# Will this change to a Trainium2 kernel pass its check?

The kernel runs 3 model parts in a row (nomic, lumina, bloom560) on the 8 cores of one Trainium2 chip. It is written with Tile and Bass and kept as a source tree under src/, which a build step joins into one file. The check builds it, runs it in the instruction-level simulator with the race detector on, and compares the outputs with a reference. The source before the change passes.

## The change

~~~diff
--- a/src/common/attention.py
+++ b/src/common/attention.py
@@ -7,13 +7,11 @@
 from src.common.sems import Count, Ring, Slot
 MAXROW = slice(64, 65)
 LAG = 2
-WIDE = (0, 2, 4)
-PRODUCTS = (6, 7)
 def constants(KT, QT, V):
     return [(KT[64:128, :, :], -1.0), (QT[64:128, :, :], 0.0), (V[:, :, :, 64:128], 1.0)]
 class Attention:
-    def __init__(self, core, name, small, region, sums_region, queries, unit, keys):
-        self.core, self.name, self.unit, self.keys = core, name, unit, keys
+    def __init__(self, core, name, small, region, sums_region, queries, unit, keys, firsts, products):
+        self.core, self.name, self.unit, self.keys, self.firsts, self.banks = core, name, unit, keys, firsts, products
         self.tiles, self.query_tiles = keys // 128, queries // 128
         self.parts = ceil(keys / (2 * BANK))
         self.width = keys // (2 * self.parts)
@@ -24,14 +22,16 @@
         self.scaled, self.exps, self.products = [], {}, {}
     def bind(self, KT, QT, V, dest):
         self.KT, self.QT, self.V, self.dest = KT, QT, V, dest
-    def guard(self, fork):
+    def guard(self, fork, ready):
         with fork.body():
+            for m in ready:
+                m.wait(self.core.nc.tensor)
             self._maxima()
     def _maxima(self):
         core, pe, v, act = self.core, self.core.nc.tensor, self.core.nc.vector, self.core.nc.scalar
         pes, dves, acts = (Count(core.tc, f"{self.name}_max_{eng}") for eng in ("pe", "dve", "act"))
-        wide, rows = core.banks.wide(*WIDE), Ring(Slot(core.banks.slot[b].view) for b in PRODUCTS)
-        for slot, b in zip(rows.slots, PRODUCTS):
+        wide, rows = core.banks.wide(*self.firsts), Ring(Slot(core.banks.slot[b].view) for b in self.banks)
+        for slot, b in zip(rows.slots, self.banks):
             slot.give(*core.banks.slot[b].owed)
         for h in range(3):
             for q in range(self.query_tiles):
@@ -56,12 +56,14 @@
                 out, in_ = self.QT[MAXROW, h, 128 * first:128 * last], bank[0:1, 0:128 * (last - first)]
                 slot.give(acts.by(act.activation(out, in_, mybir.ActivationFunctionType.Copy)))
         acts.mark().wait(pe)
-    def run(self, units, beside=()):
-        self.units, n = units, self.tiles // 2
+    def run(self, units, valued, beside=(), on_dve=(), late=((), ())):
+        self.units, self.valued, self.on_dve, n = units, valued, on_dve, self.tiles // 2
         steps = [(u, s) for u in range(len(units)) for s in range(n)]
-        self.wide = self.core.banks.wide(*WIDE)
+        self.wide = self.core.banks.wide(*self.firsts)
         for i in range(len(steps) + LAG + 2):
             if i < len(steps):
+                for m in late[1] if steps[i] == (late[0], 0) else ():
+                    m.wait(self.core.nc.tensor)
                 self._scores(*steps[i])
             if LAG <= i < len(steps) + LAG:
                 self._product(*steps[i - LAG])
@@ -87,9 +89,10 @@
     def _product(self, u, s):
         core, h = self.core, self.units[u][0]
         p, mark = self.exps.pop((u, s))
-        bank = core.banks.slot[PRODUCTS[u % 2]]
+        bank = core.banks.slot[self.banks[u % 2]]
         ps = (bank.view if s else bank.take(core.nc.tensor))[:, 0:self.unit]
-        mark.wait(core.nc.tensor)
+        for m in (*(() if u or s else self.valued), mark):
+            m.wait(core.nc.tensor)
         for b in range(2):
             kt = 2 * s + b
             inst = core.nc.tensor.matmul(ps, lhsT=self.V[:, kt, h, :], rhs=p.view[:, b, :], start=kt == 0, stop=kt == self.tiles - 1)
@@ -97,10 +100,14 @@
         p.give(self.products[u])
     def _normalize(self, u):
         core, v, (h, j) = self.core, self.core.nc.vector, self.units[u]
-        bank, done, w = core.banks.slot[PRODUCTS[u % 2]], self.products.pop(u), self.unit
-        sums = self.sums.take(core.nc.scalar)[:, :]
-        ln = core.on_act(sums, bank.view[64:128, 0:w], "Ln", (done,))
-        core.on_act(sums, sums, "Exp", (ln,), scale=-1.0).wait(v)
+        bank, done, w = core.banks.slot[self.banks[u % 2]], self.products.pop(u), self.unit
+        sums = self.sums.take(v if u in self.on_dve else core.nc.scalar)[:, :]
+        if u in self.on_dve:
+            done.wait(v)
+            core.dve.by(v.reciprocal(sums, bank.view[64:128, 0:w])).wait(v)
+        else:
+            ln = core.on_act(sums, bank.view[64:128, 0:w], "Ln", (done,))
+            core.on_act(sums, sums, "Exp", (ln,), scale=-1.0).wait(v)
         mark = core.dve.by(v.tensor_mul(self.dest(h, slice(w * j, w * (j + 1))), bank.view[0:64, 0:w], sums))
         bank.give(mark)
         self.sums.give(mark)
--- a/src/lumina/attention.py
+++ b/src/lumina/attention.py
@@ -7,13 +7,13 @@
     return after[0]
 def bound(core):
     t = core.t
-    att = Attention(core, "l_att", t["small"], t["l_att_at"], t["l_att_at"], T, UNIT, T)
+    att = Attention(core, "l_att", t["small"], t["l_att_at"], t["l_att_at"], T, UNIT, T, (6, 4, 0), (2, 3))
     def dest(h, cols):
         return t["l_mixA"][64 * h:64 * (h + 1), cols] if h < 2 else t["l_mixB"][:, cols]
     att.bind(t["l_KT"], t["l_QT"], t["l_V"], dest)
     return att
-UNITS = [(h, j) for j in (1, 0) for h in range(2)] + [(2, 1), (2, 0)]
-ORDER = (range(4, 8), range(8, 12), range(2, 4), range(2))
+UNITS = [(h, j) for j in range(2) for h in range(2)] + [(2, 1), (2, 0)]
+ORDER = (range(8, 12), range(4, 8), range(2, 4), range(2))
 def send(core, exchange, scaled):
     t = core.t
     def single(slots):
@@ -24,6 +24,6 @@
     def pair(slots):
         return lambda r: [(r ^ s, t["l_mixT"][:, s if s > 3 else 8 + s, :], t["l_mixA"][:, BLOCK * s:BLOCK * (s + 1)]) for s in slots]
     far, near = range(4, 8), range(4)
-    moves = pair(far), pair(near), single(far), single(near)
+    moves = pair(near), pair(far), single(far), single(near)
     return [exchange.post(f"l_mix{i}", m, [scaled[last]]) for i, (m, last) in enumerate(zip(moves, (1, 3, 4, 5)))]
 
--- a/src/lumina/flow.py
+++ b/src/lumina/flow.py
@@ -13,16 +13,18 @@
 from src.lumina.config import EARLY, FT, KD, UNIT
 def layer(core, exchange, own, near, far, y_came):
     pe, v = core.nc.tensor, core.nc.vector
-    rope = Rope(core, core.t["l_rope_at"], UNIT, "pairs", core.banks.ring(0, 4, 5), core.banks.ring(2), core.banks.ring(1))
-    vring, tiles = core.banks.ring(3, 6, 7), iter(range(8))
+    rope = Rope(core, core.t["l_rope_at"], UNIT, "pairs", core.banks.ring(0, 4, 5), core.banks.ring(2, 3), core.banks.ring(1))
+    vring, tiles, valued = core.banks.ring(6, 7), iter(range(8)), []
     att = l_att.bound(core)
     fork = Fork(core, core.t["l_bound"]["flag"][:, :], [core.l_bounded])
     jobs = [[l_qkv.job(core, kind, chunk) for kind in ("single", "keys", "queries")] for chunk in range(2)]
+    def value():
+        valued.append(l_qkv.value(core, vring, next(tiles)))
     def begin(chunk, first, *marks):
         for ms in (first, marks):
             for m in ms:
                 m.wait(pe)
-            l_qkv.value(core, vring, next(tiles))
+            value()
         rope.flush()
         for job in jobs[chunk]:
             rope.open(job)
@@ -30,26 +32,26 @@
     near[1].wait(pe)
     for job in jobs[0][:2]:
         rope.run(job)
-        l_qkv.value(core, vring, next(tiles))
+        value()
     rope.run(jobs[0][2])
     begin(1, [far[0]])
     far[1].wait(pe)
     for i, job in enumerate(jobs[1]):
         rope.run(job)
         if i < 2:
-            l_qkv.value(core, vring, next(tiles))
+            value()
+    keyed = core.dve.mark()
+    while len(valued) < 8:
+        value()
     turned = rope.flush()
-    for b in tiles:
-        l_qkv.value(core, vring, b)
-    turned.wait(pe)
     for m in far:
         m.wait(v)
-    core.l_padded.wait(pe)
-    core.act.mark().wait(pe)
+    for m in (core.l_padded, keyed):
+        m.wait(pe)
     b_cache.values(core, core.now())
-    att.guard(fork)
+    att.guard(fork, [turned])
     gates = [partial(l_out.gate, core, k) for ks in l_att.ORDER for k in ks]
-    scaled = att.run(l_att.UNITS, [[], *(gates[3 * i:3 * i + 3] for i in range(4))])
+    scaled = att.run(l_att.UNITS, valued, [[], *(gates[3 * i:3 * i + 3] for i in range(4))], late=(2, [turned]))
     arrived, attended = l_att.send(core, exchange, scaled), core.now()
     x2 = l_out.project(core, arrived)
     projected = core.pe.mark()
--- a/src/lumina/inputs.py
+++ b/src/lumina/inputs.py
@@ -21,7 +21,7 @@
 def out_projection(core, after):
     def load(rows, k, first):
         core.stream.load(f"l_wo{k}", core.t["l_wo"][rows, k, :], core.ins["lumina_w_o"][bass.ds(first, rows.stop - rows.start), :], after)
-    for k, s in enumerate((4, 5, 6, 7, 0, 1, 2, 3)):
+    for k, s in (*zip(range(4, 8), range(4)), *zip(range(4), range(4, 8))):
         load(slice(0, 128), 4 + k, xored(core.pid >> 1, s // 2) * 384 + ((core.pid + s % 2) & 1) * 192)
     for g in (2, 3, 0, 1):
         for i in range(2):
--- a/src/lumina/out_proj.py
+++ b/src/lumina/out_proj.py
@@ -3,6 +3,7 @@
 from src.common.norms import scaled, scales
 from src.lumina.attention import ORDER
 from src.lumina.config import BLOCK, D, EPS, KD, NEXT, QUARTER
+OUT, TURNED = (0, 1, 4, 5), (6, 7, 2, 3)
 def gate(core, k):
     wo, v = core.t["l_wo"], core.nc.vector
     core.stream.need(v, f"l_wo{k}")
@@ -10,7 +11,7 @@
 def project(core, arrived):
     t, pe, v = core.t, core.nc.tensor, core.nc.vector
     quarters = [slice(QUARTER * q, QUARTER * (q + 1)) for q in range(4)]
-    banks = [core.banks.slot[q].take(pe)[:, 0:QUARTER] for q in range(4)]
+    banks = [core.banks.slot[b].take(pe)[:, 0:QUARTER] for b in OUT]
     for q, ps in enumerate(banks):
         at = QUARTER * q % (D // 2)
         accumulate(core, ps, [(core.c["ident"], t["n_y_main"][:, at:at + QUARTER])], stop=False)
@@ -31,7 +32,8 @@
     for m in arrived:
         m.left.wait(core.nc.scalar)
     for q, ps in enumerate(banks):
-        core.banks.slot[q].give(*core.banks.slot[q].owed, core.on_act(core.t["l_x2"][:, QUARTER * q:QUARTER * (q + 1)], ps, "Copy"))
+        bank = core.banks.slot[OUT[q]]
+        bank.give(*bank.owed, core.on_act(core.t["l_x2"][:, QUARTER * q:QUARTER * (q + 1)], ps, "Copy"))
 def normalize(core, banks):
     t, pe, v = core.t, core.nc.tensor, core.nc.vector
     mo, flat = t["l_mo"][1], t["l_modT"][:, :, :].rearrange("p r m -> p (r m)")
@@ -40,8 +42,8 @@
     turned, n = [], KD // 4
     for q, x2 in enumerate(banks):
         mark = scaled(core, mo, 128, t["l_xn2"][:, QUARTER * q:QUARTER * (q + 1)], x2, moved, q % 2)
-        core.banks.slot[q].give(mark)
-        bank = core.banks.slot[4 + q]
+        core.banks.slot[OUT[q]].give(mark)
+        bank = core.banks.slot[TURNED[q]]
         ps = half_words(bank.take(pe))[:, 0:n * BLOCK].rearrange("p (k c) -> p k c", c=BLOCK)
         mark.wait(pe)
         turned.append((bank, ps, core.pe.by(transposes(core, [(ps[:, i, :], t["l_xn2"][:, 128 * (n * q + i):128 * (n * q + i + 1)]) for i in range(n)]))))
--- a/src/lumina/qkv.py
+++ b/src/lumina/qkv.py
@@ -25,5 +25,7 @@
     ps = bank.take(pe)[:, 0:64 * HEADS]
     accumulate(core, ps, [(t["l_xnT"][:, b, k, :], t["l_wf"][:, k, 384:576]) for k in range(KX)], stop=False)
     done = core.pe.by(accumulate(core, ps, [(t["l_ones"][:, :], t["l_vbias"][:, :])], start=False))
-    bank.give(copy_out(core, b % 2 or b > 3, t["l_V"][:, b, :, 0:64], ps.rearrange("p (h e) -> p h e", e=64), done))
+    mark = copy_out(core, b % 2 or b > 3, t["l_V"][:, b, :, 0:64], ps.rearrange("p (h e) -> p h e", e=64), done)
+    bank.give(mark)
+    return mark
 
--- a/src/nomic/attention.py
+++ b/src/nomic/attention.py
@@ -10,7 +10,7 @@
     return mark
 def bound(core):
     t = core.t
-    att = Attention(core, "n_att", t["n_att_at"], t["n_att_at"], t["n_sums_at"], OWN, UNIT, T)
+    att = Attention(core, "n_att", t["n_att_at"], t["n_att_at"], t["n_sums_at"], OWN, UNIT, T, (0, 2, 4), (6, 7))
     def dest(h, cols):
         return t["n_mixA"][64 * h:64 * (h + 1), cols] if h < 2 else t["n_mixB"][:, cols]
     att.bind(t["n_KT"], t["n_QT"], t["n_V"], dest)
--- a/src/nomic/bound.py
+++ b/src/nomic/bound.py
@@ -16,11 +16,11 @@
         mark = self.core.on_act(sq.view[:, :], ps, "Square")
         self.waiting.append((job.kinds, sq, mark))
         return mark
-    def sums(self):
+    def sums(self, but=0):
         core, pe = self.core, self.core.nc.tensor
         if self.at == {"q": 0, "k": KEYS}:
             self.bank.take(pe)
-        while self.waiting:
+        while len(self.waiting) > but:
             kinds, sq, mark = self.waiting.pop(0)
             mark.wait(pe)
             for first in PLACES:
--- a/src/nomic/flow.py
+++ b/src/nomic/flow.py
@@ -44,7 +44,6 @@
     came = prep.share_x(core, exchange, [core.dve.mark(), core.act.mark()])
     n_qkv.gather_single(core)
     ready = [prep.tables(core, side) for side in range(2)]
-    n_bound.stretch(core)
     bulk(core, came)
     lengths = n_bound.Lengths(core, core.t["n_squares_at"], core.banks.slot[4])
     rope = Rope(core, core.t["n_rope_at"], UNIT, "halves", core.banks.ring(0, 1), core.banks.ring(2), lengths=lengths)
@@ -65,13 +64,17 @@
     for i, job in enumerate(jobs[2:]):
         if i == 1:
             came.wait(pe)
-        lengths.sums()
+        if i == 0:
+            lengths.sums(1)
         rope.run(job, 1)
         if i == 0:
             prep.turn_tables(core, core.banks.ring(6, 7), 1, ready[1])
             core.act.mark().wait(v)
+        if i == 1:
+            n_bound.stretch(core)
         if i % 2 == 0:
             n_qkv.value(core, vring, next(tiles))
+        lengths.sums(1)
     n_qkv.value(core, vring, next(tiles))
     lengths.sums()
     longest = lengths.longest()
@@ -79,18 +82,17 @@
     n_qkv.value(core, vring, next(tiles))
     decided = n_bound.decide(core, core.banks.slot[6], [longest])
     for kt in tiles:
-        n_qkv.value(core, vring, kt)
+        valued = n_qkv.value(core, vring, kt)
     turned.wait(pe)
     came.left.wait(v)
     core.padded.wait(pe)
     fork = Fork(core, core.t["n_bound"]["flag"][:, :], [decided])
     free = [*core.now(), came.left]
     n_in.up(core, free)
+    small(core)
     l_in.modulation(core)
-    small(core)
-    core.act.mark().wait(pe)
-    att.guard(fork)
-    arrived = n_att.send(core, exchange, att.run(n_att.UNITS))
+    att.guard(fork, [])
+    arrived = n_att.send(core, exchange, att.run(n_att.UNITS, [valued], on_dve=range(5)))
     core.stream.quiet(arrived[-1])
     n_in.down(core, free)
     l_in.tables(core)
@@ -112,10 +114,10 @@
             core.l_bounded = l_bound.stretch(core)
             core.l_bounded.wait(v)
             core.l_spread = l_prep.spread(core)
-        if m == 9:
-            core.l_bounded = l_bound.decide(core, core.banks.slot[2], core.l_bounded)
         if m == 10:
             l_prep.turn(core, core.banks.ring(0, 1), core.l_spread)
+        if m == 11:
+            core.l_bounded = l_bound.decide(core, core.banks.slot[2], core.l_bounded)
     hid = n_ffn.hidden(core, marks, came, between)
     b_cache.load_keys(core, [core.pe.mark()])
     main_came = n_ffn.sibling(core, exchange, hid)
--- a/src/nomic/qkv.py
+++ b/src/nomic/qkv.py
@@ -30,5 +30,7 @@
     ps = bank.take(pe)[:, 0:64 * HEADS]
     side, at = kt // 5, 128 * (kt % 5)
     done = core.pe.by(accumulate(core, ps, [(t["n_xT"][:, side, k, at:at + 128], t["n_wqkv"][:, 2, k, :]) for k in range(KD)]))
-    bank.give(core.on_act(t["n_V"][:, kt, :, 0:64], ps.rearrange("p (h e) -> p h e", e=64), "Copy", (done,)))
+    mark = core.on_act(t["n_V"][:, kt, :, 0:64], ps.rearrange("p (h e) -> p h e", e=64), "Copy", (done,))
+    bank.give(mark)
+    return mark
 
~~~

## Review

Nothing has been read yet beyond the change itself, which moves PSUM banks, removes waits on the activation engine and reorders work in both attention layers. Which files make up src, so that the bank, mark and fork code can be found?

~~~text
$ wc -l src/*
     1 src/NAME
    97 src/bloom/attention.py
    40 src/bloom/cache.py
    14 src/bloom/config.py
    25 src/bloom/flow.py
    41 src/bloom/norm.py
    67 src/bloom/out.py
    49 src/bloom/plan.py
    28 src/bloom/qkv.py
   206 src/build.py
    25 src/common/arena.py
   107 src/common/attention.py
    24 src/common/banks.py
    32 src/common/bound.py
    51 src/common/consts.py
    46 src/common/core.py
    88 src/common/exchange.py
    18 src/common/fork.py
    67 src/common/glu.py
     3 src/common/heads.py
     7 src/common/layout.py
    14 src/common/mm.py
    38 src/common/norms.py
    42 src/common/params.py
    93 src/common/rope.py
    38 src/common/sems.py
     1 src/common/stages.py
    26 src/common/stream.py
    20 src/common/topology.py
    28 src/lumina/attention.py
    24 src/lumina/bound.py
    16 src/lumina/config.py
   102 src/lumina/ffn.py
    25 src/lumina/finish.py
    87 src/lumina/flow.py
    63 src/lumina/fold.py
    28 src/lumina/handover.py
    28 src/lumina/inputs.py
    27 src/lumina/mod.py
    86 src/lumina/out_proj.py
    76 src/lumina/plan.py
    23 src/lumina/prep.py
    28 src/lumina/qkv.py
     8 src/main.py
    26 src/nomic/attention.py
    50 src/nomic/bound.py
    16 src/nomic/config.py
    58 src/nomic/ffn.py
    25 src/nomic/finish.py
   152 src/nomic/flow.py
    45 src/nomic/inputs.py
    70 src/nomic/out_proj.py
    58 src/nomic/plan.py
    41 src/nomic/prep.py
    33 src/nomic/qkv.py
    52 src/schedule.py
  2583 total
~~~

The listing showed 2583 lines in total, with common/attention.py at 107 lines. How does the shared Attention class order its score, product and normalize steps, and which waits stand in each, before the change?

~~~text
$ cat -n src/common/attention.py | sed -n '1,80p'
1	from math import ceil
2	from concourse import mybir
3	from src.common.banks import BANK
4	from src.common.bound import SCALE
5	from src.common.core import BF16, F32
6	from src.common.mm import accumulate
7	from src.common.sems import Count, Ring, Slot
8	MAXROW = slice(64, 65)
9	LAG = 2
10	WIDE = (0, 2, 4)
11	PRODUCTS = (6, 7)
12	def constants(KT, QT, V):
13	    return [(KT[64:128, :, :], -1.0), (QT[64:128, :, :], 0.0), (V[:, :, :, 64:128], 1.0)]
14	class Attention:
15	    def __init__(self, core, name, small, region, sums_region, queries, unit, keys):
16	        self.core, self.name, self.unit, self.keys = core, name, unit, keys
17	        self.tiles, self.query_tiles = keys // 128, queries // 128
18	        self.parts = ceil(keys / (2 * BANK))
19	        self.width = keys // (2 * self.parts)
20	        self.part = small.take(f"{name}_part", [128, 3, self.query_tiles, self.parts], F32)
21	        self.top = small.take(f"{name}_top", [128, 3, self.query_tiles], BF16)
22	        self.probs = Ring(Slot(region.take(f"{name}_p{i}", [128, 2, unit], BF16)) for i in range(4))
23	        self.sums = Slot(sums_region.take(f"{name}_sums", [64, unit], F32))
24	        self.scaled, self.exps, self.products = [], {}, {}
25	    def bind(self, KT, QT, V, dest):
26	        self.KT, self.QT, self.V, self.dest = KT, QT, V, dest
27	    def guard(self, fork):
28	        with fork.body():
29	            self._maxima()
30	    def _maxima(self):
31	        core, pe, v, act = self.core, self.core.nc.tensor, self.core.nc.vector, self.core.nc.scalar
32	        pes, dves, acts = (Count(core.tc, f"{self.name}_max_{eng}") for eng in ("pe", "dve", "act"))
33	        wide, rows = core.banks.wide(*WIDE), Ring(Slot(core.banks.slot[b].view) for b in PRODUCTS)
34	        for slot, b in zip(rows.slots, PRODUCTS):
35	            slot.give(*core.banks.slot[b].owed)
36	        for h in range(3):
37	            for q in range(self.query_tiles):
38	                for p in range(self.parts):
39	                    slot = wide.next()
40	                    pair = slot.take(pe)
41	                    for b in range(2):
42	                        at = (2 * p + b) * self.width
43	                        inst = accumulate(core, pair[:, b, 0:self.width], [(self.QT[:, h, 128 * q:128 * (q + 1)], self.KT[:, h, at:at + self.width])])
44	                    pes.by(inst).wait(v)
45	                    slot.give(dves.by(v.tensor_reduce(self.part[:, h, q, p:p + 1], pair[:, :, 0:self.width], mybir.AxisListType.XY, mybir.AluOpType.max)))
46	            dves.mark().wait(v)
47	            dves.by(v.tensor_reduce(self.top[:, h, :], self.part[:, h, :, :], mybir.AxisListType.X, mybir.AluOpType.max)).wait(pe)
48	            for first in range(0, self.query_tiles, BANK // 128):
49	                last = min(first + BANK // 128, self.query_tiles)
50	                slot = rows.next()
51	                bank = slot.take(pe)
52	                for q in range(first, last):
53	                    at = 128 * (q - first)
54	                    inst = pe.matmul(bank[0:1, at:at + 128], lhsT=self.top[:, h, q:q + 1], rhs=core.c["ident"], start=True, stop=True)
55	                pes.by(inst).wait(act)
56	                out, in_ = self.QT[MAXROW, h, 128 * first:128 * last], bank[0:1, 0:128 * (last - first)]
57	                slot.give(acts.by(act.activation(out, in_, mybir.ActivationFunctionType.Copy)))
58	        acts.mark().wait(pe)
59	    def run(self, units, beside=()):
60	        self.units, n = units, self.tiles // 2
61	        steps = [(u, s) for u in range(len(units)) for s in range(n)]
62	        self.wide = self.core.banks.wide(*WIDE)
63	        for i in range(len(steps) + LAG + 2):
64	            if i < len(steps):
65	                self._scores(*steps[i])
66	            if LAG <= i < len(steps) + LAG:
67	                self._product(*steps[i - LAG])
68	            u, s = divmod(i - LAG - 1, n)
69	            if s == n - 1 and u >= 0:
70	                self._normalize(u)
71	                for f in beside[u] if u < len(beside) else ():
72	                    f()
73	        self.core.banks.unwide(self.wide)
74	        return self.scaled
75	    def _scores(self, u, s):
76	        core, (h, j) = self.core, self.units[u]
77	        slot = self.wide.next()
78	        pair = slot.take(core.nc.tensor)
79	        for b in range(2):
80	            kt = 2 * s + b
~~~

The listing gave lumina/flow.py as 87 lines, and the change edits its layer function. What does the whole lumina flow do around attention, and which marks does the tensor engine wait for there before the change?

~~~text
$ cat -n src/lumina/flow.py | sed -n '1,80p'
1	from functools import partial
2	from src.bloom import attention as b_att
3	from src.bloom import cache as b_cache
4	from src.bloom import flow as bloom
5	from src.bloom import out as b_out
6	from src.common.fork import Fork
7	from src.common.rope import Rope
8	from src.lumina import attention as l_att
9	from src.lumina import ffn as l_ffn
10	from src.lumina import finish as l_fin
11	from src.lumina import out_proj as l_out
12	from src.lumina import qkv as l_qkv
13	from src.lumina.config import EARLY, FT, KD, UNIT
14	def layer(core, exchange, own, near, far, y_came):
15	    pe, v = core.nc.tensor, core.nc.vector
16	    rope = Rope(core, core.t["l_rope_at"], UNIT, "pairs", core.banks.ring(0, 4, 5), core.banks.ring(2), core.banks.ring(1))
17	    vring, tiles = core.banks.ring(3, 6, 7), iter(range(8))
18	    att = l_att.bound(core)
19	    fork = Fork(core, core.t["l_bound"]["flag"][:, :], [core.l_bounded])
20	    jobs = [[l_qkv.job(core, kind, chunk) for kind in ("single", "keys", "queries")] for chunk in range(2)]
21	    def begin(chunk, first, *marks):
22	        for ms in (first, marks):
23	            for m in ms:
24	                m.wait(pe)
25	            l_qkv.value(core, vring, next(tiles))
26	        rope.flush()
27	        for job in jobs[chunk]:
28	            rope.open(job)
29	    begin(0, own, near[0])
30	    near[1].wait(pe)
31	    for job in jobs[0][:2]:
32	        rope.run(job)
33	        l_qkv.value(core, vring, next(tiles))
34	    rope.run(jobs[0][2])
35	    begin(1, [far[0]])
36	    far[1].wait(pe)
37	    for i, job in enumerate(jobs[1]):
38	        rope.run(job)
39	        if i < 2:
40	            l_qkv.value(core, vring, next(tiles))
41	    turned = rope.flush()
42	    for b in tiles:
43	        l_qkv.value(core, vring, b)
44	    turned.wait(pe)
45	    for m in far:
46	        m.wait(v)
47	    core.l_padded.wait(pe)
48	    core.act.mark().wait(pe)
49	    b_cache.values(core, core.now())
50	    att.guard(fork)
51	    gates = [partial(l_out.gate, core, k) for ks in l_att.ORDER for k in ks]
52	    scaled = att.run(l_att.UNITS, [[], *(gates[3 * i:3 * i + 3] for i in range(4))])
53	    arrived, attended = l_att.send(core, exchange, scaled), core.now()
54	    x2 = l_out.project(core, arrived)
55	    projected = core.pe.mark()
56	    core.stream.quiet(*arrived)
57	    b_cache.up(core, attended)
58	    b_cache.down(core, [projected, y_came.left])
59	    marks = l_out.normalize(core, x2)
60	    came, next_came = l_out.share(core, exchange, marks)
61	    l_out.keep(core, arrived, x2)
62	    joined = l_out.join(core, came, next_came)
63	    b_att.prepare(core)
64	    core.stream.quiet(came, next_came)
65	    core.l_units.load(3, [projected])
66	    b_att.loads(core)
67	    b_cache.projections(core, [*core.now(), y_came.left])
68	    l_ffn.start(core)
69	    l_ffn.first(core, core.l_units, marks, came, next_came)
70	    x2_came = l_out.share_x2(core, exchange)
71	    joined.wait(pe)
72	    l_ffn.hidden(core, core.l_units, range(2, EARLY))
73	    parts_came = l_ffn.early(core, exchange, core.dve.mark())
74	    core.stream.quiet(parts_came)
75	    core.l_units.load(2)
76	    steps = bloom.layer(core, exchange, parts_came, x2_came)
77	    between = lambda: next(steps, None)
78	    hid = l_ffn.hidden(core, core.l_units, range(6, FT), between)
79	    hid.wait(pe)
80	    states, pieces = [], len(l_ffn.PIECES)
~~~

The lines showed that lumina/flow.py 48 holds the wait of the tensor engine on the activation mark that the change deletes. What do the rest of Attention, from _scores to the end, wait for and record?

~~~text
$ cat -n src/common/attention.py | sed -n '75,107p'
75	    def _scores(self, u, s):
76	        core, (h, j) = self.core, self.units[u]
77	        slot = self.wide.next()
78	        pair = slot.take(core.nc.tensor)
79	        for b in range(2):
80	            kt = 2 * s + b
81	            inst = accumulate(core, pair[:, b, 0:self.unit], [(self.KT[:, h, 128 * kt:128 * (kt + 1)], self.QT[:, h, self.unit * j:self.unit * (j + 1)])])
82	        p, done = self.probs.next(), core.pe.by(inst)
83	        p.take(core.nc.scalar)
84	        mark = core.on_act(p.view[:, :, :], pair[:, :, 0:self.unit], "Exp", (done,), scale=SCALE)
85	        slot.give(mark)
86	        self.exps[u, s] = p, mark
87	    def _product(self, u, s):
88	        core, h = self.core, self.units[u][0]
89	        p, mark = self.exps.pop((u, s))
90	        bank = core.banks.slot[PRODUCTS[u % 2]]
91	        ps = (bank.view if s else bank.take(core.nc.tensor))[:, 0:self.unit]
92	        mark.wait(core.nc.tensor)
93	        for b in range(2):
94	            kt = 2 * s + b
95	            inst = core.nc.tensor.matmul(ps, lhsT=self.V[:, kt, h, :], rhs=p.view[:, b, :], start=kt == 0, stop=kt == self.tiles - 1)
96	        self.products[u] = core.pe.by(inst)
97	        p.give(self.products[u])
98	    def _normalize(self, u):
99	        core, v, (h, j) = self.core, self.core.nc.vector, self.units[u]
100	        bank, done, w = core.banks.slot[PRODUCTS[u % 2]], self.products.pop(u), self.unit
101	        sums = self.sums.take(core.nc.scalar)[:, :]
102	        ln = core.on_act(sums, bank.view[64:128, 0:w], "Ln", (done,))
103	        core.on_act(sums, sums, "Exp", (ln,), scale=-1.0).wait(v)
104	        mark = core.dve.by(v.tensor_mul(self.dest(h, slice(w * j, w * (j + 1))), bank.view[0:64, 0:w], sums))
105	        bank.give(mark)
106	        self.sums.give(mark)
107	        self.scaled.append(mark)
~~~

The lines showed _scores waiting through slot.take and _product through bank.take and the exp mark. How do Count, Slot, Ring and marks in sems.py turn into waits?

~~~text
$ cat -n src/common/sems.py | sed -n '1,38p'
1	class Mark:
2	    def __init__(self, count, n):
3	        self.count, self.n = count, n
4	    def wait(self, eng):
5	        self.count.wait(eng, self.n)
6	class Count:
7	    every = []
8	    def __init__(self, tc, name):
9	        self.name, self.sem, self.n, self.passed = name, tc.alloc_semaphore(name), 0, {}
10	        Count.every.append(self)
11	    def by(self, inst, step=1):
12	        inst.then_inc(self.sem, step)
13	        self.n += step
14	        return Mark(self, self.n)
15	    def mark(self):
16	        return Mark(self, self.n)
17	    def wait(self, eng, n):
18	        key = str(eng.engine)
19	        if n > self.passed.get(key, 0):
20	            eng.wait_ge(self.sem, n)
21	            self.passed[key] = n
22	class Slot:
23	    def __init__(self, view):
24	        self.view, self.owed = view, []
25	    def take(self, *engs):
26	        for mark in self.owed:
27	            for eng in engs:
28	                mark.wait(eng)
29	        return self.view
30	    def give(self, *marks):
31	        self.owed = list(marks)
32	class Ring:
33	    def __init__(self, slots):
34	        self.slots, self.turn = list(slots), 0
35	    def next(self):
36	        slot = self.slots[self.turn % len(self.slots)]
37	        self.turn += 1
38	        return slot
~~~

The attention lines use banks.wide, unwide and slot without their definition being printed. How does banks.py share what a bank still owes between single slots and wide pairs, and must a wide pair be free beforehand?

~~~text
$ cat -n src/common/banks.py | sed -n '1,24p'
1	from concourse import mybir
2	from src.common.sems import Ring, Slot
3	F32, BF16 = mybir.dt.float32, mybir.dt.bfloat16
4	BANK = 512
5	class Banks:
6	    def __init__(self, nc):
7	        self.all = nc.alloc_psum_tensor("psum_all", [128, 8 * BANK], F32)
8	        self.slot = [Slot(self.all[:, BANK * b:BANK * (b + 1)]) for b in range(8)]
9	    def ring(self, *numbers):
10	        return Ring([self.slot[b] for b in numbers])
11	    def wide(self, *firsts):
12	        ring = Ring([Slot(self.pair(b)) for b in firsts])
13	        ring.firsts = firsts
14	        for slot, b in zip(ring.slots, firsts):
15	            slot.give(*self.slot[b].owed, *self.slot[b + 1].owed)
16	        return ring
17	    def unwide(self, ring):
18	        for slot, b in zip(ring.slots, ring.firsts):
19	            self.slot[b].give(*slot.owed)
20	            self.slot[b + 1].give(*slot.owed)
21	    def pair(self, b):
22	        return self.all[:, BANK * b:BANK * (b + 2)].rearrange("p (b c) -> p b c", b=2)
23	def half_words(view):
24	    return view.bitcast(BF16)
~~~

The lumina flow builds a Rope with rings of banks, and the change gives it a second bank in its turned ring. Which bank rings does rope.py use in open, run and flush, and in which order?

~~~text
$ cat -n src/common/rope.py | sed -n '1,80p'
1	from src.common.core import BF16, F32
2	from src.common.mm import accumulate
3	from src.common.sems import Ring, Slot
4	class Job:
5	    def __init__(self, parts, cos, sin, dests, norm=None, kinds=""):
6	        self.parts, self.cos, self.sin, self.dests, self.norm, self.kinds = parts, cos, sin, dests, norm, kinds
7	class Norm:
8	    def __init__(self, bias, gain, gained, eps):
9	        self.bias, self.gain, self.gained, self.eps = bias, gain, gained, eps
10	class Rope:
11	    def __init__(self, core, region, width, swap, banks_in, banks_swap, banks_norm=None, lengths=None):
12	        self.core, self.width, self.swap, self.lengths = core, width, core.c[swap], lengths
13	        self.raw = Ring(Slot(region.take(f"rope_raw{i}", [128, width], BF16)) for i in range(3))
14	        self.part = Ring(Slot(region.take(f"rope_part{i}", [128, 2, width], BF16)) for i in range(2))
15	        self.banks_in, self.banks_swap, self.banks_norm = banks_in, banks_swap, banks_norm
16	        if banks_norm:
17	            self.square = Ring(Slot(region.take(f"rope_sq{i}", [128, width], BF16)) for i in range(2))
18	            self.inv = Ring(Slot((region.take(f"rope_ln{i}", [128, width], F32), region.take(f"rope_inv{i}", [128, width], BF16))) for i in range(2))
19	        self.pending, self.opened = [], {}
20	    def run(self, job, lag=1):
21	        self.project(job)
22	        while len(self.pending) > lag:
23	            self._turn(*self.pending.pop(0))
24	    def flush(self):
25	        while self.pending:
26	            self._turn(*self.pending.pop(0))
27	        return self.core.dve.mark()
28	    def open(self, job):
29	        bank = self.banks_in.next()
30	        ps = bank.take(self.core.nc.tensor)[:, 0:self.width]
31	        self.opened[id(job)] = bank, ps
32	        take, pairs = job.parts[0]
33	        accumulate(self.core, take(ps), pairs)
34	    def project(self, job):
35	        core, n = self.core, self.width
36	        if id(job) not in self.opened:
37	            self.open(job)
38	        bank, ps = self.opened.pop(id(job))
39	        for take, pairs in job.parts[1:]:
40	            accumulate(core, take(ps), pairs)
41	        done = core.pe.by(core.last_matmul)
42	        raw = self.raw.next()
43	        raw.take(core.nc.scalar)
44	        if job.norm:
45	            copied = core.on_act(raw.view[:, :], ps, "Identity", (done,), scale=job.norm.gain, bias=job.norm.gained)
46	            sq = self.square.next()
47	            sq.take(core.nc.scalar)
48	            squared = core.on_act(sq.view[:, :], ps, "Square", bias=job.norm.bias)
49	            bank.give(squared)
50	        else:
51	            sq = squared = None
52	            copied = core.on_act(raw.view[:, :], ps, "Copy", (done,))
53	            bank.give(self.lengths.square(job, ps))
54	        self.pending.append((job, raw, copied, sq, squared))
55	    def _scale(self, job, sq, squared):
56	        core, n = self.core, self.width
57	        bank = self.banks_norm.next()
58	        ps = bank.take(core.nc.tensor)[:, 0:n]
59	        squared.wait(core.nc.tensor)
60	        summed = core.pe.by(accumulate(core, ps, [(core.c["heads"], sq.view[:, :])]))
61	        sq.give(summed)
62	        slot = self.inv.next()
63	        ln, inv = slot.take(core.nc.scalar)
64	        mark = core.on_act(ln[:, :], ps, "Ln", (summed,), scale=1.0 / 64, bias=core.c[f"eps{job.norm.eps}"])
65	        bank.give(mark)
66	        return slot, inv, core.on_act(inv[:, :], ln[:, :], "Exp", (mark,), scale=-0.5)
67	    def _turn(self, job, raw, copied, sq, squared):
68	        core, n, v = self.core, self.width, self.core.nc.vector
69	        bank = self.banks_swap.next()
70	        ps = bank.take(core.nc.tensor)[:, 0:n]
71	        copied.wait(core.nc.tensor)
72	        swapped = core.pe.by(accumulate(core, ps, [(self.swap, raw.view[:, :])]))
73	        if job.norm:
74	            slot, inv, inverted = self._scale(job, sq, squared)
75	        part = self.part.next()
76	        part.take(v)
77	        copied.wait(v)
78	        core.dve.by(v.tensor_mul(part.view[:, 0, :], raw.view[:, :], job.cos))
79	        swapped.wait(v)
80	        both = core.dve.by(v.tensor_mul(part.view[:, 1, :], ps, job.sin))
~~~

The lines showed that Count.wait at sems.py 17 to 21 leaves out a wait whose number was already passed on that engine, so the wait on turned inside fork.body could swallow the later one. Does fork.py put the passed numbers back after the body?

~~~text
$ cat -n src/common/fork.py | sed -n '1,18p'
1	from contextlib import contextmanager
2	from src.common.sems import Count
3	class Fork:
4	    def __init__(self, core, flag, ready):
5	        self.nc = core.nc
6	        engines = [core.nc.tensor, core.nc.scalar, core.nc.vector]
7	        for eng in engines:
8	            for m in ready:
9	                m.wait(eng)
10	        self.value = core.nc.values_load(flag, engines=[eng.engine for eng in engines], min_val=0, max_val=1,
11	                                         skip_runtime_bounds_check_because="a comparison made it 0 or 1")
12	    @contextmanager
13	    def body(self):
14	        before = [(c, dict(c.passed)) for c in Count.every]
15	        with self.nc.If(self.value > 0):
16	            yield
17	        for c, passed in before:
18	            c.passed = passed
~~~

Yes: fork.py 14 and 17 to 18 restore the passed numbers, so the wait at unit 2 survives. Open hazards are bytes of l_att_at against l_rope_at and bank handovers. Where does plan.py place the lumina tiles?

~~~text
$ cat -n src/lumina/plan.py | sed -n '1,76p'
1	from src.common.arena import Region
2	from src.common.core import BF16, F32
3	from src.common.layout import END, F1, F2, FFN_STATE, KEYS, P, P_FOLDED, P_MOD, P_TABLES, P_WORK, S, W, WO
4	from src.common.norms import Moments
5	from src.common.stages import L_ATT, L_FFN, L_FIN, L_OUT, L_QKV, N_ATT, N_FFN, N_FIN, N_OUT, N_PREP, N_QKV
6	from src.lumina import bound
7	from src.lumina.config import BLOCK, D, EARLY, FT, HEADS, KD, KX, MODS, NEXT, PAIR, T
8	def place(core, low):
9	    w = Region(core, W, W + 9 * 6144, (L_QKV, L_FFN))
10	    for i in range(9):
11	        w.take(f"l_kept{i}" if i < 2 else f"l_unit{i - 2}", [128, 3072], BF16)
12	    w = Region(core, FFN_STATE + 18432, F2, (L_FFN, L_FFN))
13	    for i in range(7, 10):
14	        w.take(f"l_unit{i}", [128, 3072], BF16)
15	    Region(core, WO, F2, (L_QKV, L_OUT)).take("l_wo", [128, KD, D], BF16)
16	    Region(core, P, P_FOLDED, (N_PREP, N_FFN)).take("l_wraw", [128, 3, KD, 64 * HEADS], BF16)
17	    Region(core, P_FOLDED, P_MOD, (N_FFN, L_QKV)).take("l_wf", [128, KX, 3 * 64 * HEADS], BF16)
18	    Region(core, P_MOD, P_TABLES, (N_PREP, N_OUT)).take("l_wmod", [128, KD, MODS * 128], BF16)
19	    low.take("l_cs", [128, 2, T // 128, 32], BF16)
20	    e = Region(core, P_TABLES, S, (N_PREP, N_ATT))
21	    e.take("l_nat", [128, T // 128, 256], BF16, (N_PREP, N_FFN))
22	    Region(core, P_TABLES, S, (N_FIN, L_ATT)).take("l_m2", [128, D], BF16)
23	    e.life = (N_QKV, L_QKV)
24	    e.take("l_tabT", [128, 2, T], BF16)
25	    low.take("l_m5", [128, D], BF16)
26	    Region(core, P_WORK, S, (N_FFN, N_FFN)).take("l_fold", [128, 2, 3, 64 * HEADS], F32)
27	    Region(core, P_WORK, S, (N_FIN, N_FIN)).take("l_xn", [128, D // 2], BF16)
28	    Region(core, P_MOD, P_WORK, (N_FIN, L_QKV)).take("l_xnT", [128, 8, KX, BLOCK], BF16)
29	    core.t["l_rope_at"] = Region(core, P_WORK, P_TABLES, (L_QKV, L_QKV))
30	    core.t["l_att_at"] = Region(core, P_WORK, P_WORK + 12800, (L_ATT, L_ATT))
31	    o = Region(core, P_WORK, P_WORK + 10400, (L_OUT, L_OUT))
32	    o.take("l_xn2", [128, D], BF16)
33	    o.at += 3072
34	    Region(core, o.at, S, (L_FIN, L_FIN)).take("l_gated_y", [128, 512], F32)
35	    o.take("l_h2T_own", [128, KD, BLOCK], BF16, (L_OUT, L_FFN))
36	    e = Region(core, P + 16384, P_WORK, (L_OUT, L_FIN))
37	    e.take("l_h2b", [128, KD, NEXT], BF16)
38	    e.take("l_x2b", [128, 8, NEXT], F32)
39	    e.take("l_bparts", [128, 1024], BF16)
40	    e.take("b_oparts", [128, 1024], BF16)
41	    e.take("l_x2b_own", [128, 8, NEXT], F32)
42	    e.take("l_h2b_own", [128, KD, NEXT], BF16)
43	    e.life = (L_FFN, L_FIN)
44	    e.take("l_hidb", [128, EARLY, NEXT], BF16)
45	    e.take("l_silu", [128, 2, PAIR + NEXT], BF16)
46	    core.t["spare"] = e
47	    s = Region(core, S, END, (N_PREP, L_FIN))
48	    s.take("l_scond", [128, KD], BF16)
49	    s.take("l_modc", [128, MODS], F32)
50	    s.take("l_modT", [128, 8, MODS], F32)
51	    s.take("l_plus", [128, 2, KD], F32)
52	    s.take("l_modb", [128, 8 * MODS], BF16)
53	    s.take("l_bias", [128, 2, 3], F32)
54	    s.take("l_vbias", [1, 64 * HEADS], BF16)
55	    s.take("l_ones", [1, 128], BF16)
56	    core.t["l_mo"] = [Moments(s, f"l_mo{i}", 4) for i in range(2)]
57	    core.t["small"] = s
58	    bound.place(core, s)
59	    a = Region(core, F2, P, (L_QKV, L_ATT))
60	    a.take("l_KT", [128, HEADS, T], BF16)
61	    a.take("l_QT", [128, HEADS, T], BF16)
62	    a.take("l_V", [128, T // 128, HEADS, 128], BF16)
63	    a.life = (L_ATT, L_OUT)
64	    a.take("l_mixA", [128, T], BF16)
65	    a.take("l_mixB", [64, T], BF16)
66	    Region(core, F1 + 3072, WO, (L_QKV, L_OUT)).take("l_mixT", [128, KD, BLOCK], BF16)
67	    b = Region(core, F2, P, (L_OUT, L_FIN))
68	    b.take("l_x2", [128, D], F32)
69	    b.life = (L_OUT, L_FFN)
70	    b.take("l_h2T", [128, KD, BLOCK], BF16)
71	    b.take("l_H", [128, KD, PAIR + NEXT], BF16)
72	    g = Region(core, FFN_STATE, FFN_STATE + 18432, (L_FFN, L_FIN))
73	    g.take("l_rs", [128, D], BF16)
74	    g.take("l_y", [128, D], BF16)
75	    g.take("l_hidT", [128, FT, PAIR], BF16)
76	    g.take("l_part", [128, D], BF16)
~~~

The lines place l_rope_at (line 29) and l_att_at (line 30) both from P_WORK, so the first exps of lumina attention could write over a tile of the last rope turn, whose mark is now awaited in the guard body and at unit 2. What does the end of _turn read, write and give?

~~~text
$ cat -n src/common/rope.py | sed -n '67,93p'
67	    def _turn(self, job, raw, copied, sq, squared):
68	        core, n, v = self.core, self.width, self.core.nc.vector
69	        bank = self.banks_swap.next()
70	        ps = bank.take(core.nc.tensor)[:, 0:n]
71	        copied.wait(core.nc.tensor)
72	        swapped = core.pe.by(accumulate(core, ps, [(self.swap, raw.view[:, :])]))
73	        if job.norm:
74	            slot, inv, inverted = self._scale(job, sq, squared)
75	        part = self.part.next()
76	        part.take(v)
77	        copied.wait(v)
78	        core.dve.by(v.tensor_mul(part.view[:, 0, :], raw.view[:, :], job.cos))
79	        swapped.wait(v)
80	        both = core.dve.by(v.tensor_mul(part.view[:, 1, :], ps, job.sin))
81	        bank.give(both)
82	        raw.give(both)
83	        both.wait(v)
84	        one, two, last = part.view[:, 0, :], part.view[:, 1, :], v.tensor_add
85	        if job.norm:
86	            core.dve.by(v.tensor_add(one, one, two)).wait(v)
87	            inverted.wait(v)
88	            two, last = inv, v.tensor_mul
89	        for rows, dest in job.dests:
90	            mark = core.dve.by(last(dest, one[rows, :], two[rows, :]))
91	        if job.norm:
92	            slot.give(mark)
93	        part.give(mark)
~~~

The width of Rope and of the probability tiles is UNIT, with no number printed yet. What is UNIT in the configuration files, and what are P_WORK and P_TABLES in the layout?

~~~text
$ grep -rnE '^[A-Z_0-9, ]*(UNIT|OWN|BLOCK|KX|P_WORK|P_TABLES|HEADS|STAGES|L_ATT|QUARTER)\b.* = ' src
src/common/layout.py:4:P_WORK = P_MOD + 12288
src/common/layout.py:5:P_TABLES = P_MOD + 27648
src/nomic/config.py:3:HEADS = 3
src/nomic/config.py:5:BLOCK = MAIN + REST
src/nomic/config.py:6:OWN = 4 * BLOCK
src/nomic/config.py:7:UNIT = 2 * BLOCK
src/nomic/ffn.py:7:OWN, SIB, RESTS = slice(0, MAIN), slice(MAIN, 2 * MAIN), slice(2 * MAIN, UNIT)
src/lumina/config.py:2:KD, KX = D // 128, D // 256
src/lumina/config.py:3:HEADS = 3
src/lumina/config.py:4:BLOCK, PAIR = 128, 256
src/lumina/config.py:6:UNIT = 512
src/lumina/config.py:8:QUARTER = D // 4
~~~

UNIT is 512 in lumina/config.py and rope.py 13 to 18 put raw2 at 2048 to 3072 bytes and part1 at 5120 to 7168, raw2 under p1 and part1 under p2 and p3. The order of lumina projection against arrivals and the bank renaming sit in out_proj.py, of which no line has been printed beyond the change. Does the project function pair each arrival with the order range that the change swaps?

~~~text
$ cat -n src/lumina/out_proj.py | sed -n '1,60p'
1	from src.common.banks import half_words
2	from src.common.mm import accumulate, strided, transposes
3	from src.common.norms import scaled, scales
4	from src.lumina.attention import ORDER
5	from src.lumina.config import BLOCK, D, EPS, KD, NEXT, QUARTER
6	def gate(core, k):
7	    wo, v = core.t["l_wo"], core.nc.vector
8	    core.stream.need(v, f"l_wo{k}")
9	    core.gated[k] = core.dve.by(v.tensor_mul(wo[:, k, :], wo[:, k, :], core.t["l_m2"][:, :]))
10	def project(core, arrived):
11	    t, pe, v = core.t, core.nc.tensor, core.nc.vector
12	    quarters = [slice(QUARTER * q, QUARTER * (q + 1)) for q in range(4)]
13	    banks = [core.banks.slot[q].take(pe)[:, 0:QUARTER] for q in range(4)]
14	    for q, ps in enumerate(banks):
15	        at = QUARTER * q % (D // 2)
16	        accumulate(core, ps, [(core.c["ident"], t["n_y_main"][:, at:at + QUARTER])], stop=False)
17	    for came, ks in zip(arrived, ORDER[:-1]):
18	        for m in (came, core.gated[ks[-1]]):
19	            m.wait(pe)
20	        for ps, cols in zip(banks, quarters):
21	            accumulate(core, ps, [(t["l_mixT"][:, k, :], t["l_wo"][:, k, cols]) for k in ks], start=False, stop=False)
22	    for m in (arrived[-1], core.gated[ORDER[-1][-1]]):
23	        m.wait(pe)
24	    mo = t["l_mo"][1]
25	    for q, (ps, cols) in enumerate(zip(banks, quarters)):
26	        done = core.pe.by(accumulate(core, ps, [(t["l_mixT"][:, k, :], t["l_wo"][:, k, cols]) for k in ORDER[-1]], start=False))
27	        done.wait(v)
28	        core.dve.by(v.bn_stats(mo.raw[:, q, :], ps))
29	    return banks
30	def keep(core, arrived, banks):
31	    for m in arrived:
32	        m.left.wait(core.nc.scalar)
33	    for q, ps in enumerate(banks):
34	        core.banks.slot[q].give(*core.banks.slot[q].owed, core.on_act(core.t["l_x2"][:, QUARTER * q:QUARTER * (q + 1)], ps, "Copy"))
35	def normalize(core, banks):
36	    t, pe, v = core.t, core.nc.tensor, core.nc.vector
37	    mo, flat = t["l_mo"][1], t["l_modT"][:, :, :].rearrange("p r m -> p (r m)")
38	    core.dve.mark().wait(v)
39	    moved = scales(core, mo, 128, EPS, core.dve.by(v.bn_aggr(mo.mv[:, :], mo.raw[:, :, :])))
40	    turned, n = [], KD // 4
41	    for q, x2 in enumerate(banks):
42	        mark = scaled(core, mo, 128, t["l_xn2"][:, QUARTER * q:QUARTER * (q + 1)], x2, moved, q % 2)
43	        core.banks.slot[q].give(mark)
44	        bank = core.banks.slot[4 + q]
45	        ps = half_words(bank.take(pe))[:, 0:n * BLOCK].rearrange("p (k c) -> p k c", c=BLOCK)
46	        mark.wait(pe)
47	        turned.append((bank, ps, core.pe.by(transposes(core, [(ps[:, i, :], t["l_xn2"][:, 128 * (n * q + i):128 * (n * q + i + 1)]) for i in range(n)]))))
48	    marks = []
49	    for q, (bank, ps, done) in enumerate(turned):
50	        for i in range(n):
51	            k = n * q + i
52	            out, gain, bias = t["l_h2T_own"][:, k, :], t["l_plus"][:, 1, k:k + 1], flat[:, 3 * KD + k:3 * KD + k + 1]
53	            if q % 2:
54	                marks.append(core.on_act(out, ps[:, i, :], "Identity", (done, core.mod_ready), scale=gain, bias=bias))
55	            else:
56	                done.wait(v)
57	                marks.append(core.dve.by(v.tensor_scalar(out, ps[:, i, :], gain, bias, core.alu.mult, core.alu.add)))
58	        bank.give(marks[-1])
59	    return marks
60	def _from_first(dst, src):
~~~

Yes: out_proj.py 17 zips arrivals with ORDER, so near with range(8, 12) and far with range(4, 8) fit the swapped moves. Whether the guard branch is taken was not shown, and its skipping stays likely. Does the changed kernel race on l_att_p1 and l_att_p2 against the last lumina rope turn?

## Verdict

1. The change drops turned.wait(pe) and core.act.mark().wait(pe) before lumina attention (lumina/flow.py 44, 48). turned is now awaited in the guard body and at unit 2; keyed precedes the last turn.
2. lumina/plan.py 29 and 30 start l_rope_at and l_att_at at P_WORK. With UNIT 512 the sixth job uses rope_raw2, bytes 2048 to 3072, and rope_part1, 3072 + 2048 = 5120 to 7168. Tiles p1 (2048 to 4096) and p2 (4096 to 6144) cover parts of them.
3. The vector engine reads raw2 and writes part1 at rope.py 78 to 90. Exps of unit 0, attention.py 84, wait for scores, which wait for keyed, l_padded and wide banks 6/7, 4/5, 0/1. Bank 1 owes an activation mark (rope.py 65); bank 3, owing the last turn's mark both (rope.py 80, 81), outside the guard body first meets unit 1's product. Nothing read orders the exps of steps 1 and 2 after that turn.
4. Fork.body restores passed numbers (fork.py 17, 18), so unit 2 waits; skipping the guard is likely, not shown.
5. Closed: ORDER fits arrivals (out_proj.py 17). Open, weighed small: n_att_at after the deleted nomic wait, other readers of renamed banks.
6. The heaviest risk is step 3: a data race.

Forecast: data race.

## The check

~~~text
tile_stack_nomic_lumina_bloom560.py: 54 modules, 2449 lines
E   concourse.bass_interp.WorkerRaceCondition: Worker process crashed during simulation: 1 (exit code 1), 3 (exit code 1), 4 (exit code 1), 5 (exit code 1), 6 (exit code 1), 7 (exit code 1), 8 (exit code 1)
E   Worker 1 raised bass_rust.RaceCondition: Single-core race (core 0)
E   WRITE(timed_kernel/l_att_p1_2430) without proper synchronization with prior op READ(timed_kernel/rope_raw2_2418) which is DVE instruction #216, but this WRITE is only synchronized with DVE instructions through #215.
E   Prior Instruction I-2716 : DVE TensorTensor out=[dt.bfloat16@timed_kernel/rope_part1_2420_set:[[1024, 128], [1, 512]]] in=[dt.bfloat16@timed_kernel/rope_raw2_2418_set:[[512, 128], [1, 512]], dt.bfloat16@timed_kernel/l_tabT_156_set+512:[[2048, 128], [1, 512]]] op=AluOpType.mult  update:S[dve]++1 layer=timed_kernel
E   Current Instruction I-2920 : ACT Activation wait:S[pe]>=213 out=[dt.bfloat16@timed_kernel/l_att_p1_2430_set:[[1024, 128], [1, 1024]]] in=[dt.float32@psum_all_set+2048:[[4096, 128], [1, 1024]], 0, 0.125, 0] func=ActivationFunctionType.Exp  update:S[act]++1 layer=timed_kernel
E   Prior READ AP: PhysicalAccessPattern(ap=[[512, 128], [1, 512]], offset=0, dtype=dt.bfloat16, dynamic_ap_info=None, memref='timed_kernel/rope_raw2_2418', memsetref='timed_kernel/rope_raw2_2418_set', shape_register=None, bass_ap=None)
E   Current WRITE AP: PhysicalAccessPattern(ap=[[1024, 128], [1, 1024]], offset=0, dtype=dt.bfloat16, dynamic_ap_info=None, memref='timed_kernel/l_att_p1_2430', memsetref='timed_kernel/l_att_p1_2430_set', shape_register=None, bass_ap=None)
E   Shadow view of prior READ:1874
E   Shadow view of current WRITE:1931
E   Prior Instruction Traceback:
E     File "test_sim_stack_nomic_lumina_bloom560.py", line 1161, in test_tile_stack_nomic_lumina_bloom560
E       _rtest()
E     File "test_sim_stack_nomic_lumina_bloom560.py", line 867, in test_tile_stack_nomic_lumina_bloom560
E       _ret = tile_stack_nomic_lumina_bloom560_kernel(tc, ins, outs)
E     File "src/main.py:8, in tile_stack_nomic_lumina_bloom560_kernel
E       schedule__run(tc, ins, outs)
E     File "src/schedule.py:44, in schedule__run
E       lumina_flow__layer(core, exchange, *nomic_flow__layer(core, exchange))
E     File "src/lumina/flow.py:46, in lumina_flow__layer
E       turned = rope.flush()
E     File "src/common/rope.py:26, in flush
E       self._turn(*self.pending.pop(0))
E     File "src/common/rope.py:78, in _turn
E       core.dve.by(v.tensor_mul(part.view[:, 0, :], raw.view[:, :], job.cos))
E   Current Instruction Traceback:
E     File "test_sim_stack_nomic_lumina_bloom560.py", line 1161, in test_tile_stack_nomic_lumina_bloom560
E       _rtest()
E     File "test_sim_stack_nomic_lumina_bloom560.py", line 867, in test_tile_stack_nomic_lumina_bloom560
E       _ret = tile_stack_nomic_lumina_bloom560_kernel(tc, ins, outs)
E     File "src/main.py:8, in tile_stack_nomic_lumina_bloom560_kernel
E       schedule__run(tc, ins, outs)
E     File "src/schedule.py:44, in schedule__run
E       lumina_flow__layer(core, exchange, *nomic_flow__layer(core, exchange))
E     File "src/lumina/flow.py:54, in lumina_flow__layer
E       scaled = att.run(lumina_attention__UNITS, valued, [[], *(gates[3 * i:3 * i + 3] for i in range(4))], late=(2, [turned]))
E     File "src/common/attention.py:67, in run
E       self._scores(*steps[i])
E     File "src/common/attention.py:86, in _scores
E       mark = core.on_act(p.view[:, :, :], pair[:, :, 0:self.unit], "Exp", (done,), scale=common_bound__SCALE)
E     File "src/common/core.py:46, in on_act
E       return self.act.by(self.nc.scalar.activation(out, in_, getattr(common_core__mybir.ActivationFunctionType, func), **kw))
E   caused by RuntimeError: in instruction I-2920: OpDebugInfo(OpDebugInfoData { op_name: None, tensorizer_id: None, filename: Some("tile_stack_nomic_lumina_bloom560.py"), lineno: Some(223), bass_funcname: Some("common_core__Core.on_act"), kernel_name: Some("test_tile_stack_nomic_lumina_bloom560:timed_kernel"), 
E   (The other workers' errors are in this exception's `raised`, and on stderr.)
1 failed
~~~

## Finding the cause

Yes: the check stopped on ACT writing l_att_p1 against DVE instruction 216 reading rope_raw2, as rope.py 78 and attention.py 86 name. A cure could move the probability tiles off the last turn's tiles. Who else uses P_WORK, P_TABLES or the two attention regions?

~~~text
$ grep -rnE 'P_WORK|P_TABLES|_att_at|n_sums_at|12800|27648' src
src/bloom/plan.py:3:from src.common.layout import F1, F2, KEYS, P, P_WORK, S, WO
src/bloom/plan.py:10:    Region(core, P_WORK, P_WORK + 6144, (L_FFN, END)).take("b_wqkv", [128, 3, KD, 128], BF16)
src/bloom/plan.py:11:    a = Region(core, P_WORK + 9216, S, (L_FFN, END))
src/common/layout.py:4:P_WORK = P_MOD + 12288
src/common/layout.py:5:P_TABLES = P_MOD + 27648
src/nomic/plan.py:14:    core.t["n_att_at"] = s
src/nomic/plan.py:42:    core.t["n_sums_at"] = Region(core, k.at, P, (N_QKV, N_ATT))
src/nomic/attention.py:13:    att = Attention(core, "n_att", t["n_att_at"], t["n_att_at"], t["n_sums_at"], OWN, UNIT, T, (0, 2, 4), (6, 7))
src/lumina/plan.py:3:from src.common.layout import END, F1, F2, FFN_STATE, KEYS, P, P_FOLDED, P_MOD, P_TABLES, P_WORK, S, W, WO
src/lumina/plan.py:18:    Region(core, P_MOD, P_TABLES, (N_PREP, N_OUT)).take("l_wmod", [128, KD, MODS * 128], BF16)
src/lumina/plan.py:20:    e = Region(core, P_TABLES, S, (N_PREP, N_ATT))
src/lumina/plan.py:22:    Region(core, P_TABLES, S, (N_FIN, L_ATT)).take("l_m2", [128, D], BF16)
src/lumina/plan.py:26:    Region(core, P_WORK, S, (N_FFN, N_FFN)).take("l_fold", [128, 2, 3, 64 * HEADS], F32)
src/lumina/plan.py:27:    Region(core, P_WORK, S, (N_FIN, N_FIN)).take("l_xn", [128, D // 2], BF16)
src/lumina/plan.py:28:    Region(core, P_MOD, P_WORK, (N_FIN, L_QKV)).take("l_xnT", [128, 8, KX, BLOCK], BF16)
src/lumina/plan.py:29:    core.t["l_rope_at"] = Region(core, P_WORK, P_TABLES, (L_QKV, L_QKV))
src/lumina/plan.py:30:    core.t["l_att_at"] = Region(core, P_WORK, P_WORK + 12800, (L_ATT, L_ATT))
src/lumina/plan.py:31:    o = Region(core, P_WORK, P_WORK + 10400, (L_OUT, L_OUT))
src/lumina/plan.py:36:    e = Region(core, P + 16384, P_WORK, (L_OUT, L_FIN))
src/lumina/attention.py:10:    att = Attention(core, "l_att", t["small"], t["l_att_at"], t["l_att_at"], T, UNIT, T, (6, 4, 0), (2, 3))
~~~

bloom/plan.py has 49 lines and places tiles for later stages that could lie in the bytes behind P_WORK. Which regions does it place with a life that reaches into the lumina attention stage?

~~~text
$ cat -n src/bloom/plan.py | sed -n '1,49p'
1	from src.common.arena import Region
2	from src.common.core import BF16, F32
3	from src.common.layout import F1, F2, KEYS, P, P_WORK, S, WO
4	from src.common.stages import B_ATT, B_FFN, END, L_ATT, L_FFN, L_OUT, L_QKV, N_FIN, N_PREP
5	from src.bloom.config import B, D, FT, KD, PAST, VECTORS
6	def place(core):
7	    Region(core, KEYS, F1, (L_QKV, B_ATT)).take("b_KT", [128, B, PAST], BF16)
8	    Region(core, P, P + 16384, (L_ATT, B_ATT)).take("b_V", [128, B, 2, 256], BF16)
9	    Region(core, WO, WO + 18432, (N_FIN, N_FIN)).take("b_K", [128, B, 2, 256], BF16)
10	    Region(core, P_WORK, P_WORK + 6144, (L_FFN, END)).take("b_wqkv", [128, 3, KD, 128], BF16)
11	    a = Region(core, P_WORK + 9216, S, (L_FFN, END))
12	    a.take("b_wu", [128, KD, 128 * FT], BF16, (L_OUT, END))
13	    a.take("b_scores", [128, PAST + 4], F32)
14	    a.take("b_alibi", [128, PAST], F32)
15	    a.take("b_P", [128, PAST + 4], BF16)
16	    Region(core, F1, WO, (L_FFN, END)).take("b_wd", [128, FT, D], BF16)
17	    c = Region(core, F2 + 6144 + 3072 + 6528, P, (L_FFN, END))
18	    c.take("b_parts", [128, D], BF16)
19	    c.take("b_wo", [128, D], BF16)
20	    s = core.t["spare"]
21	    s.life = (L_FFN, END)
22	    r = core.t["small"]
23	    r.life = (N_PREP, END)
24	    r.take("b_vec", [128, len(VECTORS), KD], BF16)
25	    s.take("b_xT", [128, KD, B], BF16)
26	    s.take("b_x", [128, KD, B], F32)
27	    s.take("b_c", [128, KD, B], F32)
28	    s.take("b_sq", [128, KD, B], F32)
29	    s.take("b_h", [128, KD, B], BF16)
30	    s.take("b_mom", [128, 3, B], F32)
31	    s.take("b_qkv", [128, 3, B], F32)
32	    s.take("b_Q", [128, B, 32], BF16)
33	    s.take("b_qk", [128, 4, 2, B], F32)
34	    s.take("b_one", [128, 1], F32)
35	    s.take("b_slope", [128, 2], BF16)
36	    s.take("b_stat", [128, 8], F32)
37	    s.take("b_diag", [128, 2, B], F32)
38	    s.take("b_PT", [128, 4, 128], BF16)
39	    s.take("b_mid", [128, 2, B], F32)
40	    s.take("b_mixT", [128, B], BF16)
41	    s.take("b_xlow", [128, KD, B], BF16)
42	    s.take("b_cols", [128, len(VECTORS), KD], F32)
43	    s.take("b_y", [128, KD, B], F32)
44	    s.take("b_pre", [128, FT, B], F32)
45	    s.take("b_hid", [128, FT, B], BF16)
46	    s.take("b_bias", [1, D], BF16)
47	    s.take("b_ones", [1, B], BF16)
48	    e = Region(core, F2 + 6144, F2 + 15744, (B_FFN, END))
49	    e.take("b_out", [B, D], BF16)
~~~

The grep on P_WORK and the bloom plan are to be joined with the offsets of the layout names. What does layout.py give for P, P_FOLDED, P_MOD, S and the others?

~~~text
$ cat -n src/common/layout.py | sed -n '1,7p'
1	LOW, W, A, F1, WO, F2, P, S, END = 16512, 26624, 70400, 101248, 109568, 146432, 169728, 226304, 229368
2	P_FOLDED = P + 13824
3	P_MOD = P_FOLDED + 6912
4	P_WORK = P_MOD + 12288
5	P_TABLES = P_MOD + 27648
6	FFN_STATE = WO
7	KEYS = F1 - 16384
~~~

The patch must copy whole lines of the changed Attention class. How do the constructor lines of src/common/attention.py read now?

~~~text
$ cat -n src/common/attention.py | sed -n '8,36p'
8	MAXROW = slice(64, 65)
9	LAG = 2
10	def constants(KT, QT, V):
11	    return [(KT[64:128, :, :], -1.0), (QT[64:128, :, :], 0.0), (V[:, :, :, 64:128], 1.0)]
12	class Attention:
13	    def __init__(self, core, name, small, region, sums_region, queries, unit, keys, firsts, products):
14	        self.core, self.name, self.unit, self.keys, self.firsts, self.banks = core, name, unit, keys, firsts, products
15	        self.tiles, self.query_tiles = keys // 128, queries // 128
16	        self.parts = ceil(keys / (2 * BANK))
17	        self.width = keys // (2 * self.parts)
18	        self.part = small.take(f"{name}_part", [128, 3, self.query_tiles, self.parts], F32)
19	        self.top = small.take(f"{name}_top", [128, 3, self.query_tiles], BF16)
20	        self.probs = Ring(Slot(region.take(f"{name}_p{i}", [128, 2, unit], BF16)) for i in range(4))
21	        self.sums = Slot(sums_region.take(f"{name}_sums", [64, unit], F32))
22	        self.scaled, self.exps, self.products = [], {}, {}
23	    def bind(self, KT, QT, V, dest):
24	        self.KT, self.QT, self.V, self.dest = KT, QT, V, dest
25	    def guard(self, fork, ready):
26	        with fork.body():
27	            for m in ready:
28	                m.wait(self.core.nc.tensor)
29	            self._maxima()
30	    def _maxima(self):
31	        core, pe, v, act = self.core, self.core.nc.tensor, self.core.nc.vector, self.core.nc.scalar
32	        pes, dves, acts = (Count(core.tc, f"{self.name}_max_{eng}") for eng in ("pe", "dve", "act"))
33	        wide, rows = core.banks.wide(*self.firsts), Ring(Slot(core.banks.slot[b].view) for b in self.banks)
34	        for slot, b in zip(rows.slots, self.banks):
35	            slot.give(*core.banks.slot[b].owed)
36	        for h in range(3):
~~~

bloom/plan.py puts b_wu from P_WORK + 9216 with L_OUT as first stage, loaded after attended, so bytes up to P_WORK + 15360 are usable in L_ATT. Do separate places at 0, 3072, 7168, 9216 and 12288 keep the attention tiles off raw2 and part1 and let the run pass?

The message names ACT writing l_att_p1 (attention.py 86, unit 0, step 1) against DVE 216, the read of rope_raw2 at rope.py 78 in rope.flush (lumina/flow.py 46). l_rope_at and l_att_at both start at P_WORK (lumina/plan.py 29, 30), so p1 at 2048 to 4096 covers raw2 at 2048 to 3072, and p2, p3 cover part1 at 5120 to 7168. The change replaced turned.wait(pe) before attention by keyed, which is taken before the flush; turned is awaited in the guard body and at unit 2. The patch puts p0 on raw0 and raw1, p1 on part0, p2 on the squares, p3 on ln0 and the sums on ln1. Their last vector accesses lie before keyed; the squares are read by PE, and the PE waits for exps cover ln1.

~~~diff
--- a/src/common/attention.py
+++ b/src/common/attention.py
@@ -17,7 +17,7 @@
         self.width = keys // (2 * self.parts)
         self.part = small.take(f"{name}_part", [128, 3, self.query_tiles, self.parts], F32)
         self.top = small.take(f"{name}_top", [128, 3, self.query_tiles], BF16)
-        self.probs = Ring(Slot(region.take(f"{name}_p{i}", [128, 2, unit], BF16)) for i in range(4))
+        self.probs = Ring(Slot(r.take(f"{name}_p{i}", [128, 2, unit], BF16)) for i, r in enumerate(region))
         self.sums = Slot(sums_region.take(f"{name}_sums", [64, unit], F32))
         self.scaled, self.exps, self.products = [], {}, {}
     def bind(self, KT, QT, V, dest):
--- a/src/lumina/attention.py
+++ b/src/lumina/attention.py
@@ -7,7 +7,7 @@
     return after[0]
 def bound(core):
     t = core.t
-    att = Attention(core, "l_att", t["small"], t["l_att_at"], t["l_att_at"], T, UNIT, T, (6, 4, 0), (2, 3))
+    att = Attention(core, "l_att", t["small"], t["l_att_at"][:4], t["l_att_at"][4], T, UNIT, T, (6, 4, 0), (2, 3))
     def dest(h, cols):
         return t["l_mixA"][64 * h:64 * (h + 1), cols] if h < 2 else t["l_mixB"][:, cols]
     att.bind(t["l_KT"], t["l_QT"], t["l_V"], dest)
--- a/src/lumina/plan.py
+++ b/src/lumina/plan.py
@@ -27,7 +27,7 @@
     Region(core, P_WORK, S, (N_FIN, N_FIN)).take("l_xn", [128, D // 2], BF16)
     Region(core, P_MOD, P_WORK, (N_FIN, L_QKV)).take("l_xnT", [128, 8, KX, BLOCK], BF16)
     core.t["l_rope_at"] = Region(core, P_WORK, P_TABLES, (L_QKV, L_QKV))
-    core.t["l_att_at"] = Region(core, P_WORK, P_WORK + 12800, (L_ATT, L_ATT))
+    core.t["l_att_at"] = [Region(core, P_WORK + at, P_WORK + at + 2048, (L_ATT, L_ATT)) for at in (0, 3072, 7168, 9216, 12288)]
     o = Region(core, P_WORK, P_WORK + 10400, (L_OUT, L_OUT))
     o.take("l_xn2", [128, D], BF16)
     o.at += 3072
--- a/src/nomic/attention.py
+++ b/src/nomic/attention.py
@@ -10,7 +10,7 @@
     return mark
 def bound(core):
     t = core.t
-    att = Attention(core, "n_att", t["n_att_at"], t["n_att_at"], t["n_sums_at"], OWN, UNIT, T, (0, 2, 4), (6, 7))
+    att = Attention(core, "n_att", t["n_att_at"], [t["n_att_at"]] * 4, t["n_sums_at"], OWN, UNIT, T, (0, 2, 4), (6, 7))
     def dest(h, cols):
         return t["n_mixA"][64 * h:64 * (h + 1), cols] if h < 2 else t["n_mixB"][:, cols]
     att.bind(t["n_KT"], t["n_QT"], t["n_V"], dest)
~~~

The race between l_att_p1 and rope_raw2 goes away, with no race on rope_part1 behind it, since no early attention tile lies on bytes of the last vector turn. The kernel likely passes; later bank changes in the lumina projection have not run yet and remain the smaller risk.

~~~text
tile_stack_nomic_lumina_bloom560.py: 54 modules, 2449 lines
Relative error of output 0 in the simulator: 4.432e-03
Relative error of output 1 in the simulator: 5.052e-03
Relative error of output 2 in the simulator: 6.678e-03
1 passed
~~~

The fix was run again with one part left out at a time (lines of the changed kernel):
- src/common/attention.py:20: needed; without it: E   AttributeError: 'list' object has no attribute 'take'
- src/lumina/attention.py:10: needed; without it: E   AttributeError: 'list' object has no attribute 'take'
- src/lumina/plan.py:30: needed; without it: E   TypeError: 'common_arena__Region' object is not subscriptable
- src/nomic/attention.py:13: needed; without it: E   TypeError: 'common_arena__Region' object is not iterable

## Why

In the source before the change, lumina/flow.py made the tensor engine wait for turned before attention. The change waits there for keyed, taken before rope.flush, and for turned in the guard body and at unit 2. As l_rope_at and l_att_at both started at P_WORK, l_att_p1 shared bytes with rope_raw2. The run raised RaceCondition: the ACT Exp write of l_att_p1 was synchronized with DVE through #215, while #216 read rope_raw2 in the flush. Placing the attention tiles off rope_raw2 and rope_part1 made the check pass with the late wait kept. The runs do not isolate rope_part1: the partial patches stopped on Python errors. In these versions, early Exp writes held with the wait for turned ahead of attention or with tiles off rope_raw2 and rope_part1, and failed with neither.

Read before the verdict: src/common/attention.py:1-80, src/lumina/flow.py:1-80, src/common/attention.py:75-107, src/common/sems.py:1-38, src/common/banks.py:1-24, src/common/rope.py:1-80, src/common/fork.py:1-18, src/lumina/plan.py:1-76, src/common/rope.py:67-93, src/lumina/out_proj.py:1-60.
